# Will this change to a Trainium2 kernel pass its check?

The kernel runs 3 model parts in a row (granite350, mixerl, yuan) on the 8 cores of one Trainium2 chip. It is written with Tile and Bass and kept as a source tree under src/, which a build step joins into one file. The check builds it, runs it in the instruction-level simulator with the race detector on, and compares the outputs with a reference. The source before the change passes.

## The change

~~~diff
--- a/src/granite350/attention.py
+++ b/src/granite350/attention.py
@@ -9,10 +9,10 @@
 def run(S, nc, k):
     m, c, ar = k.g, k.consts, k.arena
     k.attn = st = State()
+    warm.keep(S, nc, k, 6, 8)
     for q, mark in enumerate(keys.turn(S, nc, k, 0, 4)):
         st.ready[q] = [mark]
     warm.keep(S, nc, k, 6, 6)
-    rotated = (S.pool, S.pool.mark(query.combine(nc.gpsimd, k, 1)))
     st.vx_ready = keys.values(S, nc, k)
     for t in scores.ORDER:
         scores.unit(S, nc, k, 0, t)
@@ -22,25 +22,30 @@
     for kv in range(4):
         units = [lambda t=t: scores.unit(S, nc, k, kv + 1, t) for t in scores.ORDER]
         if kv == 0:
-            between = units + nothing + [lambda: scores.rows(S, nc, k, 1)]
+            between = nothing + units + [lambda: (scores.rows(S, nc, k, 1), project(S, nc, k))]
         elif kv == 1:
-            between = [lambda: second(S, nc, k, rotated)] + units + [lambda: scores.rows(S, nc, k, 2)]
+            between = [lambda: turn(S, nc, k)] + units + [lambda: scores.rows(S, nc, k, 2)]
         elif kv == 2:
             between = units + nothing + [lambda: scores.rows(S, nc, k, 3)]
         else:
             between = nothing + [lambda: flip(S, nc, k, 0)] + 4 * nothing
         probs.head(S, nc, k, kv, between)
     nc.scalar.preload_act_table(ACT.Silu)
-    S.leave(S.pe, m.kall, m.kT, m.qT, m.mrow, m.vx, m.qr, m.mixN, c.ident, c.mask, c.maskT, c.zeros, *m.p)
+    S.leave(S.pe, m.hT, k.stream.tiles["w_q1"], m.kall, m.kT, m.qT, m.mrow, m.vx, m.qr, m.mixN, c.ident, c.mask, c.maskT, c.zeros, *m.p)
     S.leave(S.act, m.kT, m.qT, *m.p)
-    S.leave(S.dve, m.kT, m.qT, m.mrow, m.mixN, m.mixT, m.small)
+    S.leave(S.dve, m.kT, m.qT, m.mrow, m.mixN, m.mixT, m.small, m.rope_a, m.rope_b, k.cos, k.sin)
     S.leave(S.pool, m.qr, m.rope_a, m.rope_b)
-def second(S, nc, k, rotated):
+def project(S, nc, k):
+    st = k.attn
+    S.pe.wait(S.dve, st.max_done[6])
+    st.rotated = query.second(S, nc, k, 1)
+    st.bank1 = S.dve.n
+def turn(S, nc, k):
     st = k.attn
     S.pe.wait(S.dve, st.max_done[7])
     marks = keys.turn(S, nc, k, 1, 0)
-    marks += [query.turn(S, nc, k, kv, kv, rotated) for kv in (2, 3)]
-    st.ready[2] = st.ready[3] = marks
+    marks += [query.turn(S, nc, k, kv, kv, st.rotated) for kv in (2, 3)]
+    st.ready[2] = st.ready[3] = [*marks, (S.dve, st.bank1)]
 def flip(S, nc, k, kp):
     m, c, st = k.g, k.consts, k.attn
     S.pe.wait(S.dve, st.max_done[15])
--- a/src/granite350/mixout.py
+++ b/src/granite350/mixout.py
@@ -7,16 +7,16 @@
     m, c, ar, st = k.g, k.consts, k.arena, k.attn
     S.pe.wait(S.act, st.exp_done[19])
     done = []
-    for kp in range(2):
-        wo = k.stream.tiles[f"w_o{kp}"]
-        if kp:
+    for kp, n in ((0, 0), (1, None), (0, 1), (1, 0), (1, 1)):
+        if n is None:
             flip(S, nc, k, 1)
+            continue
         for mark in st.mix_ready[kp]:
             S.pe.wait(*mark)
-        for n in range(2):
-            for g in range(4):
-                last = nc.tensor.matmul(ar.bank(4 + n), lhsT=m.mixT[:, kp, g, :], rhs=wo[:, g, 512 * n : 512 * n + 512], start=kp + g == 0, stop=kp == 1 and g == 3)
-            done += [S.pe.mark(last)] * kp
+        wo = k.stream.tiles[f"w_o{kp}"]
+        for g in range(4):
+            last = nc.tensor.matmul(ar.bank(4 + n), lhsT=m.mixT[:, kp, g, :], rhs=wo[:, g, 512 * n : 512 * n + 512], start=kp + g == 0, stop=kp == 1 and g == 3)
+        done += [S.pe.mark(last)] * kp
     S.leave(S.pe, *[k.stream.tiles[f"w_o{n}"] for n in range(2)])
     rows, flips = [], []
     for n in range(2):
--- a/src/granite350/plan.py
+++ b/src/granite350/plan.py
@@ -46,8 +46,9 @@
     for q, n in enumerate(("w_k", "w_v")):
         kv.append((w[n].rearrange("(h p k) n -> p h (k n)", h=2, k=4), lambda t, q=q: t[:, q].rearrange("p (h k) n -> p h (k n)", h=2)))
     stream.add("wkv", [128, 2, 8, 256], kv)
-    for h in range(2):
-        stream.add(f"w_q{h}", [128, 4, 1024], [(rows("w_q", h), lambda t: t[:])])
+    for n in range(2):
+        parts = [(rows("w_q", h, slice(512 * n, 512 * n + 512)), lambda t, h=h: t[:, 4 * h : 4 * h + 4, :]) for h in range(2)]
+        stream.add(f"w_q{n}", [128, 8, 512], parts)
     wo = w["w_o"].rearrange("(kp kv g e) n -> kp kv e g n", kp=2, kv=2, g=4)
     for kp in range(2):
         stream.add(f"w_o{kp}", [128, 4, 1024], [(wo[kp, kv], lambda t, kv=kv: t[64 * kv : 64 * kv + 64]) for kv in range(2)])
--- a/src/granite350/query.py
+++ b/src/granite350/query.py
@@ -1,31 +1,28 @@
 from src.common import transpose, warm
+from src.common.matmul import accumulate
 from src.common.types import BF
 from src.granite350 import rope
-def project(S, nc, k):
+def first(S, nc, k):
     m, ar = k.g, k.arena
-    done = {}
-    for h in range(2):
-        wq = k.stream.tiles[f"w_q{h}"]
-        for i in range(4):
-            for n in range(2):
-                last = nc.tensor.matmul(ar.bank(n), lhsT=m.hT[:, 4 * h + i, :], rhs=wq[:, i, 512 * n : 512 * n + 512], start=h + i == 0, stop=h == 1 and i == 3)
-                if h == 1 and i == 3:
-                    done[n] = S.pe.mark(last)
-    warm.keep(S, nc, k, 5, 12)
-    S.dve.wait(S.pe, done[0])
-    S.dve.settle(products(nc, k, 0))
+    S.dve.wait(S.pe, project(S, nc, k, 0, 0))
+    warm.keep(S, nc, k, 5, 16)
+    S.dve.settle(products(nc, k, 0, 0))
     ready = (S.dve, S.dve.mark(combine(nc.vector, k, 0)))
     for kv in range(2):
         turn(S, nc, k, kv, 6 + kv, ready)
-    S.dve.wait(S.pe, done[1])
-    S.dve.mark(products(nc, k, 1))
-    k.consts.turn_rows(S, nc, ar.bank(4))
-    S.leave(S.pe, m.hT, m.qr, k.consts.ident, k.consts.zeros, ar.pairs[0], ar.pairs[2], ar.pairs[3], *[k.stream.tiles[f"w_q{n}"] for n in range(2)])
-    S.leave(S.dve, m.rope_a, m.rope_b, m.qr, m.qT, m.small, k.cos, k.sin, k.consts.cols, ar.pairs[0], ar.pairs[2], ar.pairs[3])
+    S.leave(S.pe, m.hT, m.qr, k.consts.ident, k.consts.zeros, ar.pairs[0], ar.pairs[2], ar.pairs[3], k.stream.tiles["w_q0"])
+    S.leave(S.dve, m.rope_a, m.rope_b, m.qr, m.qT, m.small, k.cos, k.sin, ar.pairs[0], ar.pairs[3])
     S.leave(S.act, m.qT, ar.pairs[3])
-def products(nc, k, n):
+def second(S, nc, k, bank):
+    S.dve.wait(S.pe, project(S, nc, k, 1, bank))
+    S.pool.wait(S.dve, S.dve.mark(products(nc, k, 1, bank)))
+    return S.pool, S.pool.mark(combine(nc.gpsimd, k, 1))
+def project(S, nc, k, n, bank):
+    wq = k.stream.tiles[f"w_q{n}"]
+    return accumulate(S, nc, k.arena.bank(bank), [(k.g.hT[:, i, :], wq[:, i, :]) for i in range(8)])
+def products(nc, k, n, bank):
     half = slice(512 * n, 512 * n + 512)
-    return rope.products(nc, k, k.arena.bank(n), k.g.rope_a[:, half], k.g.rope_b[:, half])
+    return rope.products(nc, k, k.arena.bank(bank), k.g.rope_a[:, half], k.g.rope_b[:, half])
 def combine(eng, k, n):
     half = slice(512 * n, 512 * n + 512)
     return rope.combine(eng, k.g.qr[:, half], k.g.rope_a[:, half], k.g.rope_b[:, half])
--- a/src/mixerl/channels.py
+++ b/src/mixerl/channels.py
@@ -6,11 +6,12 @@
 def norm(S, nc, k, tiles):
     m, c, ar = k.m, k.consts, k.arena
     stats = {j: m.small[:, 16 * j : 16 * j + 16] for j in tiles}
+    power = {}
     for j in tiles:
         S.pool.wait(S.dve, norms.mean_var(S, nc, m.x2full[:, :, j, :], stats[j]))
-    var = m.small[:, 16 * tiles[0] : 16 * tiles[-1] + 16].rearrange("p (j s) -> p j s", s=16)[:, :, 13]
-    S.dve.wait(S.pool, norms.rsqrt(S, nc, var, var, 1.0, C.EPS, c.half[:].broadcast_to((128, len(tiles)))))
+        power[j] = norms.rsqrt(S, nc, stats[j][:, 13:14], stats[j][:, 13:14], 1.0, C.EPS, c.half[:])
     for j in tiles:
+        S.dve.wait(S.pool, power[j])
         h = S.dve.mark(norms.apply(nc, m.hj[j][:].rearrange("p (c f) -> p c f", c=8), m.x2full[:, :, j, :], stats[j]))
         S.pe.wait(S.dve, h)
         out = ar.bank(NORM_BANKS[j]).bitcast(BF)
--- a/src/schedule.py
+++ b/src/schedule.py
@@ -57,23 +57,24 @@
         rows = (nc.sync, c.raw, k.sems["rows"], list(c.row_loads()))
         own = [(nc.sync, tile, k.sems[n], [(tile[:], src[:].unsqueeze(0).broadcast_to((128, 128)))]) for n, (tile, src) in k.rows.items()]
         cos, sin = (front.own_rows(k, n, t) for n, t in (("cos", k.cos), ("sin", k.sin)))
-        k.stream.batch(gains[0], front.own_rows(k, "x", g.x), "wkv", cos, sin, "w_q1", gains[1], rows, *own)
+        k.stream.batch(gains[0], front.own_rows(k, "x", g.x), "wkv", cos, sin, "w_q0")
         with k.beats.section("granite_front") as S:
             front.run(S, nc, k)
         ex.send(g.kall[:], g.kr[:], repeat="R (j i) f -> S (R i) j f", sizes={"i": 16})
         ex.send(g.vall[:], g.v[:], repeat="R (j i) f -> S (R i) j f", sizes={"i": 16})
         with k.beats.section("granite_query") as S:
-            query.project(S, nc, k)
-        k.stream.batch("y_in1", behind=(g.kall, g.vall))
+            query.first(S, nc, k)
+        k.stream.batch("w_q1", "w_o1", gains[1], rows, *own, "y_in1", behind=(g.kall, g.vall))
         with k.beats.section("granite_own") as S:
             attention.run(S, nc, k)
             mixout.run(S, nc, k)
             mlp.own(S, nc, k)
         ex.pair(g.xr[:], g.xo[:])
         k.stream.batch("y_in3")
-        fold(k, 0, 2, "pool")
         with k.beats.section("granite_other") as S:
             mlp.carry(k)
+            S.act.wait(S.dve, c.turn_rows(S, nc, k.arena.bank(3)))
+            yuan_fold.run(S, nc, k, (0, 1), S.pool, nc.gpsimd)
             mlp.hidden(S, nc, k, 1, lambda: yuan_fold.run(S, nc, k, (2, 3), S.dve, nc.vector))
             mlp.down(S, nc, k)
         ex.pair(g.got[:], g.part[:])
@@ -103,7 +104,7 @@
         with k.beats.section("mixer_second_up") as S:
             channels.second_up(S, nc, k)
         fold(k, 7, 8, "dve")
-        waiting(k, 6, 16)
+        waiting(k, 6, 40)
         with k.beats.section("mixer_output0") as S:
             output.run(S, nc, k, 0)
         ex.send(flat(m.y1[0]), m.y1o[0][:].rearrange("p j f -> p (j f)"), repeat="R p f -> S p R f")
~~~

## Review

The diff moves w_q1 from the first stream batch to one that sits behind g.kall and g.vall, and reads hT and w_q1 later, in granite_own. The hunk of src/granite350/plan.py reshapes w_q0 and w_q1: where are hT, rope_a, rope_b, kall, vall and the streamed weights placed, and which of them share bytes?

~~~text
$ cat -n src/granite350/plan.py | sed -n '1,75p'
1	from types import SimpleNamespace
2	from src.common.arena import RECV
3	from src.common.types import BF, F32
4	ORDER = "(h p k) -> p h k"
5	def tensors(ar):
6	    def at(cell, name, shape, dtype=BF, at=0):
7	        return ar.cell(cell, "g_" + name, shape, dtype, at)
8	    return SimpleNamespace(
9	        x=at("x", "x", [128, 1024]),
10	        y0=at("y0", "y0", [128, 1024]),
11	        hT=at("hT", "hT", [128, 8, 128]),
12	        rope_a=at("rope_a", "rope_a", [128, 1024], F32),
13	        rope_b=at("rope_b", "rope_b", [128, 1024], F32),
14	        kr=at("kr", "kr", [128, 256]),
15	        v=at("v", "v", [128, 256]),
16	        qr=at("qr", "qr", [128, 1024]),
17	        vx=at("vx", "vx", [128, 8, 4, 65]),
18	        kT=at("kT", "kT", [128, 4, 8, 128]),
19	        qT=at("qT", "qT", [128, 4, 8, 4, 16]),
20	        p=[at("p", f"p{i}", [128, 512], at=1024 * i) for i in range(4)],
21	        mixT=at("mixT", "mixT", [128, 2, 4, 128]),
22	        mixN=at("mixN", "mixN", [128, 2, 4, 2, 64]),
23	        small=at("small", "small", [128, 64], F32),
24	        mrow=at("small", "mrow", [128, 16], at=256),
25	        junk0=at("mixT", "junk0", [128, 1024]),
26	        x1=at("rope_a", "x1", [128, 1024], F32),
27	        hidT=at("rope_b", "hidT", [128, 4, 4, 128]),
28	        x1b=at("qr", "x1b", [128, 1024]),
29	        xs=at("xs", "xs", [128, 1024]),
30	        xo=at("xo", "xo", [128, 1026]),
31	        sg=[at("p", f"sg{i}", [128, 512], F32, 2048 * i) for i in range(2)],
32	        hid=[at("mixN", f"hid{i}", [128, 512], at=1024 * i) for i in range(2)],
33	        junk=at("qT", "junk", [128, 1024]),
34	        part=at("part", "part", [128, 1024]),
35	        xr=ar.place("g_xr", [128, 1026], BF, RECV + 36352),
36	        got=ar.place("g_got", [128, 1024], BF, RECV + 36352 + 2080),
37	        kall=ar.place("g_kall", [128, 8, 256], BF, RECV),
38	        vall=ar.place("g_vall", [128, 8, 256], BF, RECV + 4096),
39	    )
40	def tile(x, t):
41	    return x.rearrange("p (h c k) -> p h k c", h=2, k=4)[:, t // 4, t % 4, :]
42	def loads(stream, w):
43	    def rows(name, h, cols=slice(0, 1024)):
44	        return w[name].rearrange("(h p k) n -> p h k n", h=2, k=4)[:, h, :, cols]
45	    kv = []
46	    for q, n in enumerate(("w_k", "w_v")):
47	        kv.append((w[n].rearrange("(h p k) n -> p h (k n)", h=2, k=4), lambda t, q=q: t[:, q].rearrange("p (h k) n -> p h (k n)", h=2)))
48	    stream.add("wkv", [128, 2, 8, 256], kv)
49	    for h in range(2):
50	        stream.add(f"w_q{h}", [128, 4, 1024], [(rows("w_q", h), lambda t: t[:])])
51	    wo = w["w_o"].rearrange("(kp kv g e) n -> kp kv e g n", kp=2, kv=2, g=4)
52	    for kp in range(2):
53	        stream.add(f"w_o{kp}", [128, 4, 1024], [(wo[kp, kv], lambda t, kv=kv: t[64 * kv : 64 * kv + 64]) for kv in range(2)])
54	    for name in ("w_gate", "w_up"):
55	        for h in range(2):
56	            stream.add(f"{name}{h}", [128, 4, 1024], [(rows(name, h), lambda t: t[:])])
57	    down = w["w_down"].rearrange("(f p k) n -> f p k n", f=2, k=4)
58	    for f in range(2):
59	        stream.add(f"w_down{f}", [128, 4, 1024], [(down[f], lambda t: t[:])])
~~~

Lines 9 to 34 put each tile in a named cell: x1 shares cell rope_a and hidT shares rope_b. Lines 35 to 38 place xr, got, kall and vall at offsets from RECV, kall at RECV itself and vall 4096 bytes on; lines 7 and 48 to 50 leave the bytes of the cells and streamed weights to ar.cell and stream.add. Where are cell, place, stream.add and batch defined, and who calls batch?

~~~text
$ grep -rnE 'def (cell|place|add|batch|bank|leave|settle|mark|wait|turn_rows|keep|accumulate|own_rows|rsqrt|send)\b|stream\.(batch|add)\(|turn_rows|Stream\(' src
src/schedule.py:41:    k.stream = Stream(ar, tc)
src/schedule.py:60:        k.stream.batch(gains[0], front.own_rows(k, "x", g.x), "wkv", cos, sin, "w_q1", gains[1], rows, *own)
src/schedule.py:67:        k.stream.batch("y_in1", behind=(g.kall, g.vall))
src/schedule.py:73:        k.stream.batch("y_in3")
src/schedule.py:80:        k.stream.batch("y_in7")
src/schedule.py:99:        k.stream.batch("y_down2", behind=(m.x2full,))
src/common/warm.py:1:def keep(S, nc, k, bank, count):
src/common/section.py:4:    def mark(self, inst):
src/common/section.py:8:    def settle(self, inst):
src/common/section.py:11:    def wait(self, line, n):
src/common/section.py:29:    def leave(self, line, *tensors):
src/common/arena.py:20:    def place(self, name, shape, dtype, offset):
src/common/arena.py:22:    def cell(self, cell, name, shape, dtype, at=0, wide=False):
src/common/arena.py:29:    def bank(self, i):
src/common/stream.py:9:    def add(self, name, shape, parts):
src/common/stream.py:11:    def batch(self, *items, behind=()):
src/common/consts.py:51:    def turn_rows(self, S, nc, bank):
src/common/matmul.py:1:def accumulate(S, nc, out, pairs, first=True, last=True):
src/common/exchange.py:8:    def send(self, out, src, **pattern):
src/common/norms.py:7:def rsqrt(S, nc, out, in_, scale, eps, half):
src/granite350/query.py:22:    k.consts.turn_rows(S, nc, ar.bank(4))
src/granite350/front.py:7:def own_rows(k, name, tile):
src/granite350/plan.py:48:    stream.add("wkv", [128, 2, 8, 256], kv)
src/granite350/plan.py:50:        stream.add(f"w_q{h}", [128, 4, 1024], [(rows("w_q", h), lambda t: t[:])])
src/granite350/plan.py:53:        stream.add(f"w_o{kp}", [128, 4, 1024], [(wo[kp, kv], lambda t, kv=kv: t[64 * kv : 64 * kv + 64]) for kv in range(2)])
src/granite350/plan.py:56:            stream.add(f"{name}{h}", [128, 4, 1024], [(rows(name, h), lambda t: t[:])])
src/granite350/plan.py:59:        stream.add(f"w_down{f}", [128, 4, 1024], [(down[f], lambda t: t[:])])
src/build.py:181:    def place(name):
src/mixerl/plan.py:32:    stream.add("m_tok", [128, 3072], tok)
src/mixerl/plan.py:33:    stream.add("m_up", [128, 8, 512], [(w["w_c0up"].rearrange("(p k) n -> p k n", p=128), lambda t: t[:])])
src/mixerl/plan.py:34:    stream.add("m_down", [128, 4, 1024], [(w["w_c0down"].rearrange("(k p) n -> p k n", p=128), lambda t: t[:])])
src/yuan/plan.py:34:        stream.add(f"y_in{i}", [128, 4, C.OWN], parts)
src/yuan/plan.py:40:        stream.add(f"y_down{i}", [128, 2, C.DIM], parts)
~~~

The result shows batch at line 11 and add at line 9 of src/common/stream.py, with calls at lines 60, 67, 73, 80 and 99 of src/schedule.py. Line 60 names w_q1 where the change names w_q0, and line 67 gains w_q1 and w_o1 ahead of y_in1. How does batch treat a name, which queue carries it, what does behind wait for, and how are slots allotted?

~~~text
$ cat -n src/common/stream.py | sed -n '1,40p'
1	from src.common.arena import SLOT, SLOTS
2	from src.common.types import BF
3	RINGS = 16
4	class Stream:
5	    def __init__(self, arena, tc):
6	        self.tc, self.nc, self.arena, self.n, self.batches = tc, tc.nc, arena, 0, 0
7	        self.sems = [tc.alloc_semaphore(f"ring{i}") for i in range(RINGS)]
8	        self.plan, self.tiles = [], {}
9	    def add(self, name, shape, parts):
10	        self.plan.append((name, shape, parts))
11	    def batch(self, *items, behind=()):
12	        self.batches += 1
13	        done = {}
14	        with self.tc.tile_critical(name=f"stream{self.batches}", done=done):
15	            if behind:
16	                self.nc.sync.keepalive_nop([self.nc.sync.lower_ap(b[:]) for b in behind])
17	            for item in items:
18	                for eng, tile, sem, copies in self._upto(item) if isinstance(item, str) else [item]:
19	                    for out, src in copies:
20	                        eng.dma_start(out=out, in_=src).then_inc(sem, 16)
21	                    done.setdefault((sem, 16 * len(copies)), []).extend([tile[:], *(b[:] for b in behind)])
22	                    behind = ()
23	    def _upto(self, last):
24	        name = None
25	        while name != last:
26	            name, shape, parts = self.plan[self.n]
27	            tile = self.tiles[name] = self.arena.place(name, shape, BF, SLOT * (self.n % SLOTS))
28	            yield self.nc.sync, tile, self.sems[self.n % RINGS], [(part(tile), src) for src, part in parts]
29	            self.n += 1
~~~

The grep pointed to cell, place and bank at lines 20 to 29 of src/common/arena.py, and line 2 of src/granite350/plan.py imports RECV from there. Where do the cells rope_a, hT and the receive area lie, and do the bytes of the streamed ring of weights meet any of them?

~~~text
$ cat -n src/common/arena.py | sed -n '1,50p'
1	from src.common.types import F32, U8
2	SLOT, SLOTS = 8192, 13
3	RING, CONST, RECV, WORK = 0, 106496, 110592, 163328
4	END = 212832
5	CELLS = dict(
6	    x=2048, y0=2048, hT=2048, rope_a=4096, rope_b=4096, kr=512, v=512, qr=2048, vx=4160, kT=8192, qT=4096, p=4096,
7	    mixT=2048, mixN=2048, small=512, small2=512, xs=2080, xo=2080, part=2048,
8	)
9	class Arena:
10	    def __init__(self, nc, stack):
11	        self.nc = nc
12	        self.base = -(-nc.sbuf_base // 32) * 32
13	        stack.enter_context(nc.sbuf_tensor("arena", [128, END], U8))
14	        at, self.cells = WORK, {}
15	        for name, size in CELLS.items():
16	            self.cells[name] = (at, at + size)
17	            at += size
18	        assert at <= END, at
19	        self.pairs = [nc.alloc_psum_tensor(f"pair{i}", [128, 1024], F32) for i in range(4)]
20	    def place(self, name, shape, dtype, offset):
21	        return self.nc.alloc_sbuf_tensor_at(name, list(shape), dtype, offset=self.base + offset)
22	    def cell(self, cell, name, shape, dtype, at=0, wide=False):
23	        a, b = self.cells[cell]
24	        size = 4 if dtype == F32 else 2
25	        for d in shape[1:]:
26	            size *= d
27	        assert wide or a + at + size <= b, (name, at, size)
28	        return self.place(name, shape, dtype, a + at)
29	    def bank(self, i):
30	        return self.pairs[i // 2][:, 512 * (i % 2) : 512 * (i % 2) + 512]
31	class Region:
32	    def __init__(self, arena, start, end):
33	        self.arena, self.at, self.end = arena, start, end
34	    def __call__(self, name, shape, dtype, size):
35	        n = size
36	        for d in shape[1:]:
37	            n *= d
38	        t = self.arena.place(name, shape, dtype, self.at)
39	        self.at += -(-n // 32) * 32
40	        assert self.at <= self.end, (name, self.at, self.end)
41	        return t
~~~

Stream.batch turns a name into the planned items not yet loaded up to it on nc.sync, puts each in slot n modulo 13 of 8192 bytes with semaphore n modulo 16, and hangs the behind tiles on the first item; the ring ends at byte 106496, below RECV at 110592 and WORK at 163328, so it meets neither cells nor receive area. Both the order of the plan and the late rows and gains matter. In src/schedule.py, what order do the plan items have, and who reads gains, rows and own?

~~~text
$ cat -n src/schedule.py | sed -n '22,101p'
22	def setup(tc, ins, stack):
23	    nc = tc.nc
24	    k = SimpleNamespace(nc=nc)
25	    k.arena = ar = Arena(nc, stack)
26	    k.w = {n.removeprefix("granite350_"): v for n, v in ins.items() if n.startswith("granite350_")}
27	    mw = {n.removeprefix("mixerl_"): v for n, v in ins.items() if n.startswith("mixerl_")}
28	    yw = {n.removeprefix("yuan_"): v for n, v in ins.items() if n.startswith("yuan_")}
29	    k.pid_sp, k.pid_pool = nc.sync.partition_id(), nc.gpsimd.partition_id()
30	    k.g, k.m, k.y = granite_plan.tensors(ar), mixer_plan.tensors(ar), yuan_plan.tensors(ar)
31	    region = Region(ar, CONST, RECV)
32	    k.consts = c = Consts(region, granite_config.BIG)
33	    k.cos, k.sin = region("cos", [128, 32], BF, 2), region("sin", [128, 32], BF, 2)
34	    k.g_t, k.b_t, k.b_dn = (region(n, [128, 128], BF, 2) for n in ("g_t", "b_t", "b_dn"))
35	    k.b_c16 = region("b_c16", [128, 8], BF, 2)
36	    k.rows = {"g_t": (k.g_t, mw["g_t0"]), "b_t": (k.b_t, mw["b_t0"]), "b_dn": (k.b_dn, mw["b_c0down"])}
37	    k.g_a, k.g_m = (c.gain(k.w[n], granite_plan.ORDER) for n in ("g_a", "g_m"))
38	    k.g_c, k.b_c = (c.gain(mw[n], "(p k) -> p k") for n in ("g_c0", "b_c0"))
39	    k.b_tu, k.b_td, k.b_up, k.g_y = (c.turned(v) for v in (mw["b_tu0"], mw["b_td0"], mw["b_c0up"], yw["g_m"]))
40	    k.ss1, k.r1, k.ss2, k.r2 = (k.g.small[:, i : i + 1] for i in range(4))
41	    k.stream = Stream(ar, tc)
42	    granite_plan.loads(k.stream, k.w)
43	    mixer_plan.loads(k.stream, mw)
44	    yuan_plan.loads(k.stream, yw)
45	    k.beats = Beats(tc)
46	    k.sems = {n: tc.alloc_semaphore(f"in_{n}") for n in ("x", "cos", "sin", "gains", "late", "rows", *k.rows)}
47	    return k
48	def run(tc, ins, outs):
49	    nc = tc.nc
50	    with ExitStack() as stack:
51	        k = setup(tc, ins, stack)
52	        g, m, y, c = k.g, k.m, k.y, k.consts
53	        buffers = [g.kall, g.vall, g.xr, g.got, m.xt, m.ht, m.x2full, *m.got, *m.y1, *y.got, y.y0, *y.y2]
54	        stack.enter_context(tc.manual_schedule())
55	        ex = Exchange(tc, stack, buffers, 16)
56	        gains = [(eng, c.gains[i], k.sems[n], list(c.gain_loads(2 * i, 2 * i + 2))) for i, (eng, n) in enumerate(((nc.scalar, "gains"), (nc.sync, "late")))]
57	        rows = (nc.sync, c.raw, k.sems["rows"], list(c.row_loads()))
58	        own = [(nc.sync, tile, k.sems[n], [(tile[:], src[:].unsqueeze(0).broadcast_to((128, 128)))]) for n, (tile, src) in k.rows.items()]
59	        cos, sin = (front.own_rows(k, n, t) for n, t in (("cos", k.cos), ("sin", k.sin)))
60	        k.stream.batch(gains[0], front.own_rows(k, "x", g.x), "wkv", cos, sin, "w_q1", gains[1], rows, *own)
61	        with k.beats.section("granite_front") as S:
62	            front.run(S, nc, k)
63	        ex.send(g.kall[:], g.kr[:], repeat="R (j i) f -> S (R i) j f", sizes={"i": 16})
64	        ex.send(g.vall[:], g.v[:], repeat="R (j i) f -> S (R i) j f", sizes={"i": 16})
65	        with k.beats.section("granite_query") as S:
66	            query.project(S, nc, k)
67	        k.stream.batch("y_in1", behind=(g.kall, g.vall))
68	        with k.beats.section("granite_own") as S:
69	            attention.run(S, nc, k)
70	            mixout.run(S, nc, k)
71	            mlp.own(S, nc, k)
72	        ex.pair(g.xr[:], g.xo[:])
73	        k.stream.batch("y_in3")
74	        fold(k, 0, 2, "pool")
75	        with k.beats.section("granite_other") as S:
76	            mlp.carry(k)
77	            mlp.hidden(S, nc, k, 1, lambda: yuan_fold.run(S, nc, k, (2, 3), S.dve, nc.vector))
78	            mlp.down(S, nc, k)
79	        ex.pair(g.got[:], g.part[:])
80	        k.stream.batch("y_in7")
81	        with k.beats.section("granite_rest") as S:
82	            mlp.rest(S, nc, k)
83	        with k.beats.section("granite_output") as S:
84	            mlp.output(S, nc, k)
85	        early = slice(0, granite_config.EARLY)
86	        ex.send(m.xt[:], g.y0[early, :], rearrange="R (j i) (S f) -> S (R i) j f", sizes={"i": 16})
87	        with k.beats.section("mixer_hand") as S:
88	            hand.run(S, nc, k)
89	        ex.send(m.ht[:], m.hn[early, :], rearrange="R (j i) (S f) -> S (R i) j f", sizes={"i": 16})
90	        with k.beats.section("mixer_wait") as S:
91	            mixer_fold.run(S, nc, k)
92	            between(S, nc, k)
93	        fold(k, 4, 5, "dve")
94	        with k.beats.section("mixer_tokens") as S:
95	            tokens.run(S, nc, k)
96	        ex.send(m.x2full[:].rearrange("p c j f -> p c (j f)"), m.x2b[:].rearrange("p j f -> p (j f)"), repeat="R p f -> S p R f")
97	        fold(k, 5, 7, "dve")
98	        waiting(k, 6, 40)
99	        k.stream.batch("y_down2", behind=(m.x2full,))
100	        with k.beats.section("mixer_channels") as S:
101	            channels.first(S, nc, k)
~~~

Setup adds the granite items as n 0 to 10 and then the mixer and yuan items; three adds for the mixer (m_tok, m_up, m_down) would make y_in0 n=14 and y_in1 n=15, and 15 modulo 13 is slot 2, where w_q1 (n=2) lies. Line 67 would then load both in one batch. Readers of gains, rows and own stay open. Do the loops around stream.add keep that numbering?

~~~text
$ grep -rnE '^def loads|^ *stream\.add|^    for i in |^    for i, |tiles\[f?"(w_q|y_in|m_)' src
src/common/reduce.py:4:    for i, part in enumerate(parts):
src/common/matmul.py:3:    for i, (lhsT, rhs) in enumerate(pairs):
src/common/norms.py:10:    for i in range(2):
src/granite350/query.py:8:        wq = k.stream.tiles[f"w_q{h}"]
src/granite350/query.py:23:    S.leave(S.pe, m.hT, m.qr, k.consts.ident, k.consts.zeros, ar.pairs[0], ar.pairs[2], ar.pairs[3], *[k.stream.tiles[f"w_q{n}"] for n in range(2)])
src/granite350/probs.py:12:    for i, pack in enumerate(PACKS):
src/granite350/plan.py:42:def loads(stream, w):
src/granite350/plan.py:48:    stream.add("wkv", [128, 2, 8, 256], kv)
src/granite350/plan.py:50:        stream.add(f"w_q{h}", [128, 4, 1024], [(rows("w_q", h), lambda t: t[:])])
src/granite350/plan.py:53:        stream.add(f"w_o{kp}", [128, 4, 1024], [(wo[kp, kv], lambda t, kv=kv: t[64 * kv : 64 * kv + 64]) for kv in range(2)])
src/granite350/plan.py:56:            stream.add(f"{name}{h}", [128, 4, 1024], [(rows(name, h), lambda t: t[:])])
src/granite350/plan.py:59:        stream.add(f"w_down{f}", [128, 4, 1024], [(down[f], lambda t: t[:])])
src/mixerl/tokens.py:7:    w = k.stream.tiles["m_tok"]
src/mixerl/tokens.py:17:    for i in range(4):
src/mixerl/plan.py:27:def loads(stream, w):
src/mixerl/plan.py:32:    stream.add("m_tok", [128, 3072], tok)
src/mixerl/plan.py:33:    stream.add("m_up", [128, 8, 512], [(w["w_c0up"].rearrange("(p k) n -> p k n", p=128), lambda t: t[:])])
src/mixerl/plan.py:34:    stream.add("m_down", [128, 4, 1024], [(w["w_c0down"].rearrange("(k p) n -> p k n", p=128), lambda t: t[:])])
src/mixerl/channels.py:24:    w = k.stream.tiles["m_up"]
src/mixerl/channels.py:36:    w = k.stream.tiles["m_down"]
src/mixerl/channels.py:39:    for i, j in enumerate(group):
src/mixerl/channels.py:55:    S.leave(S.pe, m.hT, m.gc, c.ident, k.stream.tiles["m_up"], k.stream.tiles["m_down"], *ar.pairs, *m.hj)
src/mixerl/channels.py:63:    S.leave(S.pe, m.hT, m.gc, k.stream.tiles["m_up"], *ar.pairs[0:2])
src/mixerl/channels.py:70:    S.leave(S.pe, m.gc, k.stream.tiles["m_down"], ar.pairs[2])
src/mixerl/fold.py:4:    w = k.stream.tiles["m_up"]
src/mixerl/fold.py:13:    for i in range(8):
src/yuan/plan.py:27:def loads(stream, w):
src/yuan/plan.py:28:    for i in range(8):
src/yuan/plan.py:34:        stream.add(f"y_in{i}", [128, 4, C.OWN], parts)
src/yuan/plan.py:35:    for i in range(3):
src/yuan/plan.py:40:        stream.add(f"y_down{i}", [128, 2, C.DIM], parts)
src/yuan/fold.py:3:    for i in blocks:
src/yuan/fold.py:4:        w = k.stream.tiles[f"y_in{i}"]
src/yuan/hidden.py:8:    w = [k.stream.tiles[f"y_in{i}"] for i in range(8)]
~~~

The loops show y_in0 to y_in7 after the three mixer adds, so y_in1 is n=15 in slot 2, and the new line 67 writes w_q1 and y_in1 to the same bytes in one batch, before granite_own reads w_q1. What does tile_critical order between its own DMAs, and between them and later readers, when a done map is given?

~~~text
$ grep -rnE 'tile_critical|keepalive_nop|def manual_schedule' lib/concourse
(library or docs, not printed)
~~~

The definition of tile_critical and of the done map is still sought, following line 14 of src/common/stream.py; the pages on Tile may say how a block orders its DMAs against one another. Which page and lines describe critical blocks, and races between DMAs to the same bytes?

~~~text
$ grep -rnE 'tile_critical|critical' docs
(library or docs, not printed)
~~~

The grep in docs pointed to line 118 of docs/trainium-docs/programming-models/02-tile.md: Tile itself puts no waits between the instructions of a critical block's body. Nothing so far shows what done does at entry and for aliases. How are two aliased tiles on the same bytes in one block ordered, and what makes later readers of w_q1 wait?

~~~text
$ cat -n docs/trainium-docs/programming-models/02-tile.md | sed -n '116,165p'
(library or docs, not printed)
~~~

By line 118 the two DMAs in one body, w_q1 on ring2 and y_in1 on ring15, get no wait from Tile between them. Lines 151 to 164 give Tile's share alone. What do the following lines leave to the kernel, in particular for two DMAs of one queue to the same bytes?

~~~text
$ cat -n docs/trainium-docs/programming-models/02-tile.md | sed -n '165,200p'
(library or docs, not printed)
~~~

Whether the simulator treats two DMAs issued by one engine as ordered is still open. At line 20 of src/common/stream.py, nc.sync starts both. Which lines in docs speak of the race detector and of DMAs in one queue?

~~~text
$ grep -rnE '[Rr]ace detect|detect_race|same (DMA )?(queue|ring).*(order|race)|DMAs? .*(same|one) (queue|engine).*(order|race|overlap)|out of order' docs
(library or docs, not printed)
~~~

The last results left the order of a body to the kernel, and pointed to lines 423 to 425 of 05-dma-engines.md: two DMAs that share a queue and an SDMA engine begin in sequence, but the later one may complete while writes of the earlier one are still under way. So slot 2 is unguarded; late gains, rows and own stay open. The attention hunk puts project behind max_done[6], in bank 1. Which unit of scores sets max_done[6], and in which bank, so that its wait frees bank 1 and exists by then?

~~~text
$ cat -n src/granite350/scores.py | sed -n '1,60p'
1	from src.common.types import ALU, AX
2	ORDER = (3, 2, 1, 0)
3	def unit(S, nc, k, kv, t):
4	    m, c, st = k.g, k.consts, k.attn
5	    u, turn = 4 * kv + t, 4 * kv + ORDER.index(t)
6	    pair, n = k.arena.pairs[turn % 2], 256 * (t + 1)
7	    S.pe.wait(S.dve, st.max_done.get(turn - 2, 0))
8	    for mark in st.ready[kv]:
9	        S.pe.wait(*mark)
10	    lhsT = m.qT[:, kv, 2 * t : 2 * t + 2].rearrange("p j g i -> p (j g i)")
11	    keys = m.kT[:, kv].rearrange("p b t -> p (b t)")
12	    for a in range(0, n, 512):
13	        b = min(a + 512, n)
14	        nc.tensor.matmul(pair[:, a:b], lhsT=lhsT, rhs=keys[:, a:b], start=True, stop=b < n)
15	    diag = pair[:, 256 * t : n]
16	    last = nc.tensor.matmul(diag, lhsT=c.ident[:], rhs=c.mask[:].rearrange("p b t -> p (b t)"), start=False, stop=True)
17	    S.dve.wait(S.pe, S.pe.mark(last))
18	    inst = nc.vector.tensor_reduce(m.mrow[:, u : u + 1], pair[:, 0:n], axis=AX.X, op=ALU.max, negate=True)
19	    st.max_done[turn] = S.dve.mark(inst)
20	def rows(S, nc, k, kv):
21	    m, c, st = k.g, k.consts, k.attn
22	    out = k.arena.bank(6 + kv % 2)[0:1, :]
23	    S.pe.wait(*st.bank_free.get(kv, (S.dve, 0)))
24	    S.pe.wait(S.dve, st.max_done[4 * kv + 3])
25	    for t in range(4):
26	        u = 4 * kv + t
27	        last = nc.tensor.matmul(out[:, 128 * t : 128 * t + 128], lhsT=m.mrow[:, u : u + 1], rhs=c.ident[:], start=True, stop=True)
28	    S.act.wait(S.pe, S.pe.mark(last))
29	    st.rows_done[kv] = S.act.mark(nc.scalar.copy(m.qT[64:65, kv].rearrange("p j g i -> p (j g i)"), out))
~~~

The scores lines show that turn 6 uses pairs[0], that max_done[6] is its reduction, and that it exists once the four units of kv 1 have been traced. So project waits for the right banks, and turn 8 waits on ready[2], which carries bank1. Slot 2 of the ring remains unguarded. Does the check report the two unordered DMA writes there?

## Verdict

1. The change ends the first batch at w_q0 and loads w_q1 in the second, which runs on to y_in1; w_q1 is read later, in granite_own.
2. Plan order (schedule.py 42-44; the three plan files): granite n=0-10, m_tok 11, m_up 12, m_down 13, y_in0 14, y_in1 15. stream.py 27 places n at SLOT * (n % 13): w_q1 (n=2) and y_in1 (15 - 13 = 2) share slot 2.
3. Before, w_q1 came in the first batch and was read in granite_query, ahead of the second batch, so y_in1 waited at the body's edge for those reads.
4. Now both DMAs stand in one tile_critical body (stream.py 14-20), on ring2 and ring15, with no wait between them. By 02-tile.md the order inside a body is left to the kernel, and by 05-dma-engines.md being on one queue does not make an earlier DMA's writes finish before those of a later one. The two writes to slot 2 are therefore unordered, and nothing holds y_in1 back until project has read w_q1. This weighs most: a data race is likely reported first, ahead of wrong values.
5. Bank 1: project waits for max_done[6], which is turn 6 on pairs[0] (scores.py 5-7, 19); turn 8 waits for bank1 through ready[2]. This use against the score units is closed; the transposes in turn were not read.
6. Open, weighed lower: late gains, rows and own; turn_rows in bank 3; the mixout order; the per-tile rsqrt; the leave lists.

Forecast: data race.

## The check

~~~text
tile_stack_granite350_mixerl_yuan.py: 37 modules, 1280 lines
E   concourse.bass_interp.WorkerRaceCondition: Worker process crashed during simulation: 1 (exit code 1), 2 (exit code 1), 3 (exit code 1), 4 (exit code 1), 5 (exit code 1), 6 (exit code 1), 7 (exit code 1), 8 (exit code 1)
E   Worker 1 raised bass_rust.RaceCondition: Single-core race (core 0)
E   WRITE(timed_kernel/y_in1_420) without proper synchronization with prior op WRITE(timed_kernel/w_q1_378) that updates ring2 to 16, but this WRITE only waited on ring2 >= 0. Both are SDMA packets (numbered per (queue, engine) ring, over the whole run, in the order their producers registered them): prior is packets on HWDGE queue of SP (qSPDynamicHW) engines 0,1,2,3,4,5,6,7,8,9,10,11,12,13,14,15 (#7 on engine 0); current is packets on HWDGE queue of SP (qSPDynamicHW) engines 0,1,2,3,4,5,6,7,8,9,10,11,12,13,14,15 (#36 on engine 0): same ring (engine 0), but no packet from #7 up to (not including) #36 carries DMB or WB, and a bit on the later packet itself orders nothing before it. Remedy: DMB or WB on the earlier packet (or one between them) if the producer can set it, else wait the earlier DMA's semaphore before issuing the later one.
E   Prior Instruction I-379 :  SP DMACopy wait:S[DMAHOSTGEN0_88]>=16 out=[dt.bfloat16@timed_kernel/w_q1_378_set:[[4096, 128], [512, 4], [1, 512]]] in=[dt.bfloat16@granite350_w_q_set+512:[[1024, 512], [1, 1], [1, 512]]] queue=qSPDynamicHW mode=Copy oob_is_err=True cce_op=AluOpType.bypass single_packet=False ant_dge_precooked=False  update:S[ring2]+=16 layer=timed_kernel
E   Current Instruction I-421 :  SP DMACopy out=[dt.bfloat16@timed_kernel/y_in1_420_set:[[2752, 128], [1, 688]]] in=[dt.bfloat16@yuan_w_gate_set+88064:[[688, 128], [1, 688]]] queue=qSPDynamicHW mode=Copy oob_is_err=True cce_op=AluOpType.bypass single_packet=False ant_dge_precooked=True  update:S[ring15]+=16 layer=timed_kernel
E   Prior WRITE AP: PhysicalAccessPattern(ap=[[4096, 128], [512, 4], [1, 512]], offset=0, dtype=dt.bfloat16, dynamic_ap_info=None, memref='timed_kernel/w_q1_378', memsetref='timed_kernel/w_q1_378_set', shape_register=None, bass_ap=None)
E   Current WRITE AP: PhysicalAccessPattern(ap=[[2752, 128], [1, 688]], offset=0, dtype=dt.bfloat16, dynamic_ap_info=None, memref='timed_kernel/y_in1_420', memsetref='timed_kernel/y_in1_420_set', shape_register=None, bass_ap=None)
E   Shadow view of prior WRITE:211
E   Shadow view of current WRITE:299
E   Prior Instruction Traceback:
E     File "test_sim_stack_granite350_mixerl_yuan.py", line 1161, in test_tile_stack_granite350_mixerl_yuan
E       _rtest()
E     File "test_sim_stack_granite350_mixerl_yuan.py", line 867, in test_tile_stack_granite350_mixerl_yuan
E       _ret = tile_stack_granite350_mixerl_yuan_kernel(tc, ins, outs)
E     File "src/main.py:11, in tile_stack_granite350_mixerl_yuan_kernel
E       schedule__run(tc, ins, outs)
E     File "src/schedule.py:67, in schedule__run
E       k.stream.batch("w_q1", "w_o1", gains[1], rows, *own, "y_in1", behind=(g.kall, g.vall))
E     File "src/common/stream.py:20, in batch
E       eng.dma_start(out=out, in_=src).then_inc(sem, 16)
E   Current Instruction Traceback:
E     File "test_sim_stack_granite350_mixerl_yuan.py", line 1161, in test_tile_stack_granite350_mixerl_yuan
E       _rtest()
E     File "test_sim_stack_granite350_mixerl_yuan.py", line 867, in test_tile_stack_granite350_mixerl_yuan
E       _ret = tile_stack_granite350_mixerl_yuan_kernel(tc, ins, outs)
E     File "src/main.py:11, in tile_stack_granite350_mixerl_yuan_kernel
E       schedule__run(tc, ins, outs)
E     File "src/schedule.py:67, in schedule__run
E       k.stream.batch("w_q1", "w_o1", gains[1], rows, *own, "y_in1", behind=(g.kall, g.vall))
E     File "src/common/stream.py:20, in batch
E       eng.dma_start(out=out, in_=src).then_inc(sem, 16)
E   caused by RuntimeError: in instruction I-421: OpDebugInfo(OpDebugInfoData { op_name: None, tensorizer_id: None, filename: Some("tile_stack_granite350_mixerl_yuan.py"), lineno: Some(202), bass_funcname: Some("common_stream__Stream.batch"), kernel_name: Some("test_tile_stack_granite350_mixerl_yuan:timed_kernel"), 
E   (The other workers' errors are in this exception's `raised`, and on stderr.)
1 failed
~~~

## Finding the cause

The check confirmed the race: y_in1 on ring15 overwrites w_q1 on ring2 in one body at line 67 of src/schedule.py. Before y_in1 moves behind granite_own, the open hazards on rows, own and cols deserve a look. Which lines use c.raw, c.cols, turn_rows, the gains, g_t, b_t, b_dn and the turned columns?

~~~text
$ grep -rnE '\.raw\b|\.cols\b|turn_rows|\.g_t\b|\.b_t\b|\.b_dn\b|\.b_tu|\.b_td|\.b_up|k\.g_y|k\.g_c|k\.b_c\b|k\.g_m|k\.g_a|c\.gains|\.gains\b' src
src/schedule.py:34:    k.g_t, k.b_t, k.b_dn = (region(n, [128, 128], BF, 2) for n in ("g_t", "b_t", "b_dn"))
src/schedule.py:36:    k.rows = {"g_t": (k.g_t, mw["g_t0"]), "b_t": (k.b_t, mw["b_t0"]), "b_dn": (k.b_dn, mw["b_c0down"])}
src/schedule.py:37:    k.g_a, k.g_m = (c.gain(k.w[n], granite_plan.ORDER) for n in ("g_a", "g_m"))
src/schedule.py:38:    k.g_c, k.b_c = (c.gain(mw[n], "(p k) -> p k") for n in ("g_c0", "b_c0"))
src/schedule.py:39:    k.b_tu, k.b_td, k.b_up, k.g_y = (c.turned(v) for v in (mw["b_tu0"], mw["b_td0"], mw["b_c0up"], yw["g_m"]))
src/schedule.py:56:        gains = [(eng, c.gains[i], k.sems[n], list(c.gain_loads(2 * i, 2 * i + 2))) for i, (eng, n) in enumerate(((nc.scalar, "gains"), (nc.sync, "late")))]
src/schedule.py:57:        rows = (nc.sync, c.raw, k.sems["rows"], list(c.row_loads()))
src/schedule.py:76:            S.act.wait(S.dve, c.turn_rows(S, nc, k.arena.bank(3)))
src/common/consts.py:13:        self.raw = region("raw", [32, 128], BF, 2)
src/common/consts.py:14:        self.gains = [region(f"gains{i}", [128, 16], BF, 2) for i in range(2)]
src/common/consts.py:15:        self.cols = region("cols", [128, 64], F32, 4)
src/common/consts.py:19:        self.gain_parts.append((self.gains[i // 2][:, 8 * (i % 2) : 8 * (i % 2) + 8], src.rearrange(order, p=128, k=8 if "h" not in order else 4)))
src/common/consts.py:20:        return self.cols[:, 8 * i : 8 * i + 8]
src/common/consts.py:24:        return self.cols[:, 32 + at : 32 + at + n]
src/common/consts.py:30:            yield self.raw[a:b, :], src.rearrange("(k p) -> k p", p=128)
src/common/consts.py:51:    def turn_rows(self, S, nc, bank):
src/common/consts.py:54:        S.dve.wait(S.pe, S.pe.mark(nc.tensor.transpose(out, self.raw[0:n, :], self.ident[0:n, 0:n])))
src/common/consts.py:55:        nc.vector.tensor_copy(self.cols[:, 16:32], self.gains[1][:])
src/common/consts.py:56:        done = S.dve.settle(nc.vector.tensor_copy(self.cols[:, 32 : 32 + n], out))
src/common/consts.py:57:        S.leave(S.pe, self.raw)
src/common/consts.py:58:        S.leave(S.dve, self.gains[1])
src/granite350/front.py:20:    S.dve.settle(nc.vector.tensor_copy(c.cols[:, 0:16], c.gains[0][:]))
src/granite350/front.py:32:        gain = k.g_a[:, 4 * h : 4 * h + 4].unsqueeze(2).broadcast_to((128, 4, 128))
src/granite350/front.py:54:    S.leave(S.dve, m.hT, m.kr, m.rope_a, m.rope_b, m.vx, m.qT, m.kT, m.small, c.cols, c.gains[0], c.mask, c.zeros, k.cos, k.sin, *ar.pairs[0:3])
src/granite350/mixout.py:33:        gain = k.g_m[:, 4 * n : 4 * n + 4].unsqueeze(2).broadcast_to((128, 4, 128))
src/granite350/mixout.py:48:    S.leave(S.dve, m.xs, m.x, m.x1, m.x1b, c.cols)
src/mixerl/tokens.py:4:    for vec, op in ((k.g_t, ALU.mult), (k.b_t, ALU.add)):
src/mixerl/tokens.py:15:        gelu.append(S.act.mark(nc.scalar.activation(m.gt[:, n, :], out, ACT.Gelu_apprx_tanh, bias=k.b_tu[:, n : n + 1])))
src/mixerl/tokens.py:25:        last = nc.vector.scalar_tensor_tensor(m.x2b[:, j, :], ar.bank(4 + j)[:, 0:128], k.b_td[:, j : j + 1], m.xt[:, j, :], op0=ALU.add, op1=ALU.add)
src/mixerl/tokens.py:29:        last = nc.vector.scalar_tensor_tensor(m.x2[:, j, :], ar.bank(4 + j)[:, 0:128], k.b_td[:, j : j + 1], m.xt[:, j, :], op0=ALU.add, op1=ALU.add)
src/mixerl/tokens.py:31:    S.dve.mark(nc.vector.tensor_tensor(m.x2[:], m.x2[:], k.b_dn[:].unsqueeze(1).broadcast_to((128, 3, 128)), op=ALU.add))
src/mixerl/tokens.py:33:    S.leave(S.act, m.gt, k.consts.cols, *ar.pairs[0:2])
src/mixerl/tokens.py:34:    S.leave(S.dve, m.ht, m.xt, m.x2, k.consts.cols, k.g_t, k.b_t, k.b_dn, *ar.pairs[2:4])
src/mixerl/channels.py:34:        k.gelu_done.append(S.act.mark(nc.scalar.activation(m.gc[:, n, cols], out, ACT.Gelu_apprx_tanh, bias=m.b_up[:, n : n + 1])))
src/mixerl/channels.py:57:    S.leave(S.act, m.hT, m.gc, m.b_up, m.part[0], *ar.pairs)
src/mixerl/channels.py:65:    S.leave(S.act, m.gc, m.b_up, *ar.pairs[0:2])
src/mixerl/fold.py:5:    bias = S.dve.mark(nc.vector.tensor_copy(k.b_c16[:], k.b_c))
src/mixerl/fold.py:12:    nc.vector.tensor_tensor(m.b_up[:], out, k.b_up, op=ALU.add)
src/mixerl/fold.py:14:        last = nc.vector.tensor_scalar(w[:, i, :], w[:, i, :], k.g_c[:, i : i + 1], None, op0=ALU.mult)
src/mixerl/fold.py:17:    S.leave(S.dve, w, k.b_c16, m.b_up, k.consts.cols, ar.pairs[3])
(45 lines in all)
~~~

Slot 2 is to be freed before y_in1 is written, so the leave calls of granite_own matter: line 29 of src/common/section.py defines leave. How do mark, wait and leave turn into the done map?

~~~text
$ cat -n src/common/section.py | sed -n '1,70p'
1	class Line:
2	    def __init__(self, eng, sem):
3	        self.eng, self.sem, self.n, self.met = eng, sem, 0, {}
4	    def mark(self, inst):
5	        inst.then_inc(self.sem, 1)
6	        self.n += 1
7	        return self.n
8	    def settle(self, inst):
9	        self.wait(self, self.mark(inst))
10	        return self.n
11	    def wait(self, line, n):
12	        if n > self.met.get(line, 0):
13	            self.eng.wait_ge(line.sem, n)
14	            self.met[line] = n
15	class Section:
16	    def __init__(self, tc, sems, name):
17	        self.tc, self.name, self.done = tc, name, {}
18	        nc = tc.nc
19	        self.pe, self.act, self.dve, self.pool = (Line(e, s) for e, s in zip((nc.tensor, nc.scalar, nc.vector, nc.gpsimd), sems))
20	    def __enter__(self):
21	        self.body = self.tc.tile_critical(name=self.name, done=self.done)
22	        self.body.__enter__()
23	        return self
24	    def __exit__(self, *exc):
25	        for line in (self.pe, self.act, self.dve, self.pool):
26	            if line.n:
27	                self.done.setdefault((line.sem, line.n), [])
28	        return self.body.__exit__(*exc)
29	    def leave(self, line, *tensors):
30	        if line.n:
31	            self.done.setdefault((line.sem, line.n), []).extend(t[:] for t in tensors)
32	class Beats:
33	    def __init__(self, tc):
34	        self.tc, self.k = tc, 0
35	        self.sets = [[tc.alloc_semaphore(f"{e}{i}") for e in ("pe", "act", "dve", "pool")] for i in range(2)]
36	    def section(self, name):
37	        self.k += 1
38	        return Section(self.tc, self.sets[self.k % 2], name)
~~~

The changed hunk calls turn_rows in bank 3 from granite_other, and line 51 of src/common/consts.py defines it. Which engines does it use, what does it return, and which tiles does it read and write?

~~~text
$ cat -n src/common/consts.py | sed -n '1,66p'
1	import concourse.bass as bass
2	from src.common.types import ALU, BF, F32
3	class Consts:
4	    def __init__(self, region, big):
5	        self.big = big
6	        self.ident = region("ident", [128, 128], BF, 2)
7	        self.ident32 = region("ident32", [128, 128], F32, 4)
8	        self.tri = region("tri", [128, 128], BF, 2)
9	        self.maskT = region("maskT", [128, 2, 128], BF, 2)
10	        self.mask = region("mask", [128, 2, 128], BF, 2)
11	        self.half = region("half", [128, 1], F32, 4)
12	        self.zeros = region("zeros", [128, 256], BF, 2)
13	        self.raw = region("raw", [32, 128], BF, 2)
14	        self.gains = [region(f"gains{i}", [128, 16], BF, 2) for i in range(2)]
15	        self.cols = region("cols", [128, 64], F32, 4)
16	        self.gain_parts, self.row_parts = [], []
17	    def gain(self, src, order):
18	        i = len(self.gain_parts)
19	        self.gain_parts.append((self.gains[i // 2][:, 8 * (i % 2) : 8 * (i % 2) + 8], src.rearrange(order, p=128, k=8 if "h" not in order else 4)))
20	        return self.cols[:, 8 * i : 8 * i + 8]
21	    def turned(self, src):
22	        at, n = sum(b - a for a, b, _ in self.row_parts), src.shape[0] // 128
23	        self.row_parts.append((at, at + n, src))
24	        return self.cols[:, 32 + at : 32 + at + n]
25	    def gain_loads(self, a, b):
26	        for dst, src in self.gain_parts[a:b]:
27	            yield dst.rearrange("p (h k) -> p h k", h=2) if len(src.shape) == 3 else dst, src
28	    def row_loads(self):
29	        for a, b, src in self.row_parts:
30	            yield self.raw[a:b, :], src.rearrange("(k p) -> k p", p=128)
31	    def build(self, S, nc, pid):
32	        p, g, big = S.pool, nc.gpsimd, self.big
33	        p.settle(g.memset(self.ident[:], 0.0))
34	        ident = p.mark(g.affine_select(out=self.ident[:], in_=self.ident[:], compare_op=ALU.not_equal, fill=1.0, base=0, pattern=[[-1, 128]], channel_multiplier=1))
35	        g.memset(self.half[:], -0.5)
36	        g.memset(self.maskT[:, 0, :], 0.0)
37	        p.settle(g.memset(self.tri[:], 0.0))
38	        g.memset(self.maskT[:, 1, :], big)
39	        p.settle(g.affine_select(out=self.tri[:], in_=self.tri[:], compare_op=ALU.is_ge, fill=big, base=0, pattern=[[1, 128]], channel_multiplier=-1))
40	        own = self.tri[:, bass.ds(pid * 16, 16)].unsqueeze(1).broadcast_to((128, 4, 16))
41	        for b in range(2):
42	            mask = g.tensor_copy(self.maskT[:, b, 64 * b : 64 * b + 64].rearrange("p (g i) -> p g i", g=4), own)
43	        return ident, p.settle(mask)
44	    def turn_masks(self, S, nc, bank, mask):
45	        out = bank.bitcast(BF)[:, 0:256]
46	        S.pe.wait(S.pool, mask)
47	        for b in range(2):
48	            last = nc.tensor.transpose(out[:, 128 * b : 128 * b + 128], self.maskT[:, b, :], self.ident[:])
49	        S.dve.wait(S.pe, S.pe.mark(last))
50	        return S.dve.mark(nc.vector.tensor_copy(self.mask[:].rearrange("p b t -> p (b t)"), out))
51	    def turn_rows(self, S, nc, bank):
52	        n = self.row_parts[-1][1]
53	        out = bank.bitcast(BF)[:, 0:n]
54	        S.dve.wait(S.pe, S.pe.mark(nc.tensor.transpose(out, self.raw[0:n, :], self.ident[0:n, 0:n])))
55	        nc.vector.tensor_copy(self.cols[:, 16:32], self.gains[1][:])
56	        done = S.dve.settle(nc.vector.tensor_copy(self.cols[:, 32 : 32 + n], out))
57	        S.leave(S.pe, self.raw)
58	        S.leave(S.dve, self.gains[1])
59	        return done
~~~

Lines 3 and 4 of src/yuan/fold.py read y_in blocks, and the changed granite_other folds blocks 0 and 1 on Pool. If y_in1 moves into the batch at the y_in3 line, its readers must come later in the source. Which lines of src call fold, yuan_fold.run or batch, and in which order?

~~~text
$ grep -rnE 'yuan_fold|fold\(k|stream\.batch|section\("' src
src/schedule.py:17:from src.yuan import fold as yuan_fold
src/schedule.py:60:        k.stream.batch(gains[0], front.own_rows(k, "x", g.x), "wkv", cos, sin, "w_q0")
src/schedule.py:61:        with k.beats.section("granite_front") as S:
src/schedule.py:65:        with k.beats.section("granite_query") as S:
src/schedule.py:67:        k.stream.batch("w_q1", "w_o1", gains[1], rows, *own, "y_in1", behind=(g.kall, g.vall))
src/schedule.py:68:        with k.beats.section("granite_own") as S:
src/schedule.py:73:        k.stream.batch("y_in3")
src/schedule.py:74:        with k.beats.section("granite_other") as S:
src/schedule.py:77:            yuan_fold.run(S, nc, k, (0, 1), S.pool, nc.gpsimd)
src/schedule.py:78:            mlp.hidden(S, nc, k, 1, lambda: yuan_fold.run(S, nc, k, (2, 3), S.dve, nc.vector))
src/schedule.py:81:        k.stream.batch("y_in7")
src/schedule.py:82:        with k.beats.section("granite_rest") as S:
src/schedule.py:84:        with k.beats.section("granite_output") as S:
src/schedule.py:88:        with k.beats.section("mixer_hand") as S:
src/schedule.py:91:        with k.beats.section("mixer_wait") as S:
src/schedule.py:94:        fold(k, 4, 5, "dve")
src/schedule.py:95:        with k.beats.section("mixer_tokens") as S:
src/schedule.py:98:        fold(k, 5, 7, "dve")
src/schedule.py:100:        k.stream.batch("y_down2", behind=(m.x2full,))
src/schedule.py:101:        with k.beats.section("mixer_channels") as S:
src/schedule.py:104:        with k.beats.section("mixer_second_up") as S:
src/schedule.py:106:        fold(k, 7, 8, "dve")
src/schedule.py:108:        with k.beats.section("mixer_output0") as S:
src/schedule.py:111:        with k.beats.section("mixer_second_down") as S:
src/schedule.py:115:        with k.beats.section("yuan_hidden") as S:
src/schedule.py:119:        with k.beats.section("mixer_output1") as S:
src/schedule.py:142:def fold(k, a, b, line):
src/schedule.py:143:    with k.beats.section(f"yuan_fold{a}") as S:
src/schedule.py:144:        yuan_fold.run(S, k.nc, k, range(a, b), getattr(S, line), getattr(S, line).eng)
~~~

Leave writes the done map at the count the engine then has; fold calls stand after the y_in3 batch, at lines 77 and 78, so y_in1 may move there. turn_rows in granite_other uses bank 3, raw, ident, gains[1] and cols; whether the leave lists of mlp and the Yuan fold cover cols and ident is open. Which lines of src/granite350/mlp.py use banks, waits and leaves?

~~~text
$ grep -rnE 'def |bank\(|pairs|wait\(|leave\(|mark\(|keep\(' src/granite350/mlp.py
6:def own(S, nc, k):
9:    S.act.wait(S.pool, k.r2_ready)
10:    S.dve.wait(S.pool, k.r2_ready)
12:    S.leave(S.pe, m.xs, *[k.stream.tiles[f"{w}{h}"] for w in ("w_gate", "w_up") for h in range(2)], *ar.pairs)
13:    S.leave(S.dve, m.small, *m.hid, *m.sg, *ar.pairs)
14:    S.leave(S.act, m.small, *m.sg, *ar.pairs)
15:def carry(k):
18:def hidden(S, nc, k, b, fill=None, ready=(0, 0)):
24:            S.leave(S.pe, *[k.stream.tiles[f"{name}{h}"] for h in range(2)])
31:def _products(S, nc, k, b, q, name, rows, ready):
35:        S.pe.wait(S.dve, ready[h])
37:            out = k.arena.bank(4 * b + 2 * q + n)
40:def _silu(S, nc, k, f, mark, factor):
42:    S.act.wait(S.pe, mark)
43:    S.act.wait(S.dve, k.hid_ready.get(f - 2, 0))
44:    bank = k.arena.bank(4 * (f // 2) + f % 2)
45:    k.silu_done[f] = S.act.mark(nc.scalar.activation(m.sg[f % 2][:], bank, ACT.Silu, scale=factor))
46:def _product(S, nc, k, f, mark, factor):
48:    S.dve.wait(S.pe, mark)
49:    S.dve.wait(S.act, k.silu_done[f])
50:    S.dve.wait(S.pe, k.flip_done.get(f - 2, 0))
51:    bank = k.arena.bank(4 * (f // 2) + 2 + f % 2)
52:    k.hid_ready[f] = S.dve.mark(nc.vector.scalar_tensor_tensor(m.hid[f % 2][:], bank, factor, m.sg[f % 2][:], op0=ALU.mult, op1=ALU.mult))
53:def flip(S, nc, k, f):
55:    out = k.arena.bank(f).bitcast(BF)
56:    S.pe.wait(S.dve, k.hid_ready[f])
57:    S.pe.wait(S.act, k.silu_done[f])
61:    line.wait(S.pe, k.flip_done[f])
62:    k.hidT_ready[f] = (line, line.mark(copy(m.hidT[:, f].rearrange("p k t -> p (k t)"), out[:, 0:512])))
63:def _down(S, nc, k, b, n):
67:        S.pe.wait(*k.hidT_ready[2 * b + f])
68:        pairs = [(m.hidT[:, 2 * b + f, i, :], w[:, i, 512 * n : 512 * n + 512]) for i in range(4)]
69:        mark = accumulate(S, nc, k.arena.bank(4 + 2 * b + n), pairs, first=f == 0, last=f == 1)
71:def down(S, nc, k):
73:    S.pe.wait(S.act, k.silu_done[3])
77:    S.dve.wait(S.pe, own)
78:    S.dve.mark(nc.vector.scalar_tensor_tensor(m.x1[:, 0:512], ar.bank(4), C.RESIDUAL, m.x1[:, 0:512], op0=ALU.mult, op1=ALU.add))
81:        line.wait(S.pe, _down(S, nc, k, 1, n))
83:            S.act.mark(nc.scalar.activation(m.part[:, half], ar.bank(6 + n), ACT.Copy, scale=C.RESIDUAL))
85:            S.dve.mark(nc.vector.tensor_scalar(m.part[:, half], ar.bank(6 + n), C.RESIDUAL, None, op0=ALU.mult))
(50 lines in all)
~~~

Line 77 of src/schedule.py now runs src/yuan/fold.py on Pool for blocks 0 and 1 inside granite_other. What wait and leave does run make, and does it read cols through k.g_y?

~~~text
$ cat -n src/yuan/fold.py | sed -n '1,20p'
1	from src.common.types import ACT, ALU
2	def run(S, nc, k, blocks, line, eng):
3	    for i in blocks:
4	        w = k.stream.tiles[f"y_in{i}"]
5	        second = w[:, 2:4, :].rearrange("p a n -> p (a n)")
6	        first = w[:, 0:2, :].rearrange("p a n -> p (a n)")
7	        last = nc.scalar.activation(second, second, ACT.Copy, scale=k.g_y[:, 8 + i : 9 + i])
8	        if line is S.pool:
9	            last = nc.scalar.activation(first, first, ACT.Copy, scale=k.g_y[:, i : i + 1])
10	        line.wait(S.act, S.act.mark(last))
11	        if line is S.pool:
12	            line.mark(eng.tensor_tensor(first, first, second, op=ALU.add))
13	        else:
14	            line.mark(eng.scalar_tensor_tensor(first, first, k.g_y[:, i : i + 1], second, op0=ALU.mult, op1=ALU.add))
15	        S.leave(S.act, w, k.consts.cols)
16	        S.leave(line, w)
17	        if line is S.dve:
18	            S.leave(line, k.consts.cols)
~~~

The mlp lines use banks 4 to 7 for products with b=1, and bank 3 is written by flip only behind hid_ready, which follows turn_rows on DVE; the fold leaves cols. So bank 3 is closed there. Where y_in1 stands relative to ex.pair depends on its engine. Which engine does pair in src/common/exchange.py use, and would a DMA on nc.sync ahead of it hold it up?

~~~text
$ cat -n src/common/exchange.py | sed -n '1,50p'
1	from concourse import mybir
2	from concourse.replica_groups import get_cc_xor_peer_info
3	from src.common.types import ALL, I32
4	class Exchange:
5	    def __init__(self, tc, stack, buffers, count):
6	        self.tc, self.k = tc, 0
7	        self.cc = stack.enter_context(tc.collective(replica_groups=ALL, shared_outs=[b[:] for b in buffers], sems=count))
8	    def send(self, out, src, **pattern):
9	        sem = self._next()
10	        inc = self.cc.remote_dma_broadcast_einops(out, src, remote_sem=sem, **pattern)
11	        self.cc.wait_inc(sem, inc, acquire=[out])
12	    def pair(self, out, src):
13	        sem = self._next()
14	        for arm in self.tc.SwitchCoreId([mybir.EngineType.Pool], n=128):
15	            peer = get_cc_xor_peer_info(arm.logical % 128, 1)
16	            self.cc.remote_dma(out.bitcast(I32), src.bitcast(I32), remote_sem=sem, pid=peer.peer_pid, routing_id=peer.peer_routing_id, dma_engine_mask=peer.peer_dma_mask)
17	        self.cc.wait_inc(sem, bin(peer.peer_dma_mask).count("1"), acquire=[out])
18	    def gather(self, out, src):
19	        sem = self._next()
20	        for arm in self.tc.SwitchCoreId([mybir.EngineType.Pool], n=128):
21	            core = arm.logical % 128
22	            rank = core % 8
23	            if rank:
24	                peer = get_cc_xor_peer_info(core, rank)
25	                self.cc.remote_dma(out[:, rank, :], src, remote_sem=sem, pid=peer.peer_pid, routing_id=peer.peer_routing_id, dma_engine_mask=peer.peer_dma_mask)
26	            else:
27	                masks = [get_cc_xor_peer_info(core + r, r).peer_dma_mask for r in range(1, 8)]
28	                self.cc.wait_inc(sem, sum(bin(m).count("1") for m in masks), acquire=[out])
29	    def _next(self):
30	        self.k += 1
31	        return self.cc.sems[self.k - 1]
~~~

The hold of slot 2 ends at the leave of w_q1 on PE in attention, so the point where that leave stands matters for when y_in1 can start. This follows from the attention hunk. Does the leave come after the last read of w_q1 by project, and do the transposes in turn use bank 1?

~~~text
$ cat -n src/granite350/attention.py | sed -n '1,60p'
1	from src.common import transpose, warm
2	from src.common.types import ACT, BF
3	from src.granite350 import keys, probs, query, scores
4	class State:
5	    def __init__(self):
6	        self.ready, self.vx_ready, self.packs = {}, 0, 0
7	        self.max_done, self.rows_done, self.exp_done, self.values_done = {}, {}, {}, {}
8	        self.normed, self.bank_free, self.mix_ready = {}, {}, {}
9	def run(S, nc, k):
10	    m, c, ar = k.g, k.consts, k.arena
11	    k.attn = st = State()
12	    warm.keep(S, nc, k, 6, 8)
13	    for q, mark in enumerate(keys.turn(S, nc, k, 0, 4)):
14	        st.ready[q] = [mark]
15	    warm.keep(S, nc, k, 6, 6)
16	    st.vx_ready = keys.values(S, nc, k)
17	    for t in scores.ORDER:
18	        scores.unit(S, nc, k, 0, t)
19	    S.pe.wait(*st.ready[1][0])
20	    scores.rows(S, nc, k, 0)
21	    nothing = [lambda: None]
22	    for kv in range(4):
23	        units = [lambda t=t: scores.unit(S, nc, k, kv + 1, t) for t in scores.ORDER]
24	        if kv == 0:
25	            between = nothing + units + [lambda: (scores.rows(S, nc, k, 1), project(S, nc, k))]
26	        elif kv == 1:
27	            between = [lambda: turn(S, nc, k)] + units + [lambda: scores.rows(S, nc, k, 2)]
28	        elif kv == 2:
29	            between = units + nothing + [lambda: scores.rows(S, nc, k, 3)]
30	        else:
31	            between = nothing + [lambda: flip(S, nc, k, 0)] + 4 * nothing
32	        probs.head(S, nc, k, kv, between)
33	    nc.scalar.preload_act_table(ACT.Silu)
34	    S.leave(S.pe, m.hT, k.stream.tiles["w_q1"], m.kall, m.kT, m.qT, m.mrow, m.vx, m.qr, m.mixN, c.ident, c.mask, c.maskT, c.zeros, *m.p)
35	    S.leave(S.act, m.kT, m.qT, *m.p)
36	    S.leave(S.dve, m.kT, m.qT, m.mrow, m.mixN, m.mixT, m.small, m.rope_a, m.rope_b, k.cos, k.sin)
37	    S.leave(S.pool, m.qr, m.rope_a, m.rope_b)
38	def project(S, nc, k):
39	    st = k.attn
40	    S.pe.wait(S.dve, st.max_done[6])
41	    st.rotated = query.second(S, nc, k, 1)
42	    st.bank1 = S.dve.n
43	def turn(S, nc, k):
44	    st = k.attn
45	    S.pe.wait(S.dve, st.max_done[7])
46	    marks = keys.turn(S, nc, k, 1, 0)
47	    marks += [query.turn(S, nc, k, kv, kv, st.rotated) for kv in (2, 3)]
48	    st.ready[2] = st.ready[3] = [*marks, (S.dve, st.bank1)]
49	def flip(S, nc, k, kp):
50	    m, c, st = k.g, k.consts, k.attn
51	    S.pe.wait(S.dve, st.max_done[15])
52	    S.pe.wait(S.dve, st.normed[2 * kp + 1])
53	    marks = []
54	    for half, (line, copy) in enumerate(((S.act, nc.scalar.copy), (S.dve, nc.vector.tensor_copy))):
55	        bank = k.arena.bank(2 * kp + half).bitcast(BF)
56	        srcs = [m.mixN[:, kp, t].rearrange("p a e -> p (a e)") for t in (2 * half, 2 * half + 1)]
57	        line.wait(S.pe, transpose.blocks(S, nc, c.ident, [bank[:, 0:128], bank[:, 128:256]], srcs))
58	        src = bank[:, 0:256].rearrange("p (j g i) -> p g j i", j=4, g=4)
59	        out = m.mixT[:, kp].rearrange("p g (j i) -> p g j i", j=8)[:, :, 4 * half : 4 * half + 4, :]
60	        marks.append((line, line.mark(copy(out, src))))
~~~

The leave of w_q1 at line 34 follows project, so slot 2 is held until the last read; pair runs on Pool (line 14). max_done[7] is traced ahead of the products in bank 1, so turn may write bank 1 too early if keys.turn uses it. Which banks does turn in src/granite350/keys.py take for its last argument?

~~~text
$ grep -rnE .+ src/granite350/keys.py
1:from src.common import transpose
2:from src.common.types import BF
3:def turn(S, nc, k, kp, bank):
4:    m, c = k.g, k.consts
5:    bank = k.arena.bank(bank).bitcast(BF)
6:    srcs = [m.kall[:, b, 128 * kp : 128 * kp + 128] for b in range(8)]
7:    t = transpose.blocks(S, nc, c.ident, [bank[:, 128 * b : 128 * b + 128] for b in range(8)], srcs)
8:    marks = []
9:    for q, (line, copy) in enumerate(((S.act, nc.scalar.copy), (S.dve, nc.vector.tensor_copy))):
10:        line.wait(S.pe, t)
11:        dst = m.kT[0:64, 2 * kp + q].rearrange("p b t -> p (b t)")
12:        marks.append((line, line.mark(copy(dst, bank[64 * q : 64 * q + 64, :]))))
13:    return marks
14:def values(S, nc, k):
15:    m = k.g
16:    done = S.pool.mark(nc.gpsimd.tensor_copy(m.vx[:, :, :, 0:64], m.vall[:].rearrange("p j (k e) -> p j k e", k=4)))
17:    S.leave(S.pool, m.vx, m.vall)
18:    return done
~~~

keys.turn uses the one bank passed to it, bank 0 in turn of attention, so bank 1 with the products of project is not touched there; that closes the question. Can the check pass once y_in1 is loaded by a batch traced behind granite_own and ahead of ex.pair?

The message names two DMA writes from src/common/stream.py:20, both issued by src/schedule.py:67: w_q1 (I-379, ring2), then y_in1 (I-421, ring15), which waited on ring2 >= 0 only. Stream._upto places item n in slot n % 13, and w_q1 is n=2 and y_in1 n=15, so both lie in slot 2. They stand in one tile_critical body, where Tile puts no wait between DMAs, and the one queue does not order their writes. Before the change w_q1 belonged to the first batch, and granite_query had read it ahead of the batch with y_in1. The changed line 67 set the race off by naming w_q1 and y_in1 in one batch, although w_q1 is read later, in granite_own, and left on PE at src/granite350/attention.py:34.

~~~diff
--- a/src/schedule.py
+++ b/src/schedule.py
@@ -64,11 +64,12 @@
         ex.send(g.vall[:], g.v[:], repeat="R (j i) f -> S (R i) j f", sizes={"i": 16})
         with k.beats.section("granite_query") as S:
             query.first(S, nc, k)
-        k.stream.batch("w_q1", "w_o1", gains[1], rows, *own, "y_in1", behind=(g.kall, g.vall))
+        k.stream.batch("w_q1", "w_o1", gains[1], rows, *own, "y_in0", behind=(g.kall, g.vall))
         with k.beats.section("granite_own") as S:
             attention.run(S, nc, k)
             mixout.run(S, nc, k)
             mlp.own(S, nc, k)
+        k.stream.batch("y_in1")
         ex.pair(g.xr[:], g.xo[:])
         k.stream.batch("y_in3")
         with k.beats.section("granite_other") as S:
~~~

The race on slot 2 goes: y_in1 stands in its own body behind granite_own, so Tile makes its DMAs wait for the PE value at which w_q1 is left. Its readers come later in the source. The check likely passes; the mixout order and the leave lists were not read in full.

~~~text
tile_stack_granite350_mixerl_yuan.py: 37 modules, 1281 lines
Relative error of output 0 in the simulator: 1.540e-03
Relative error of output 1 in the simulator: 3.783e-03
Relative error of output 2 in the simulator: 4.907e-03
1 passed
~~~

The fix was run again with one part left out at a time (lines of the changed kernel):
- src/schedule.py:67: needed; without it: E   IndexError: list index out of range
- src/schedule.py:72: not needed, the check passes without it.

What is left of the fix, which passes:

~~~diff
--- a/src/schedule.py
+++ b/src/schedule.py
@@ -64,7 +64,7 @@
         ex.send(g.vall[:], g.v[:], repeat="R (j i) f -> S (R i) j f", sizes={"i": 16})
         with k.beats.section("granite_query") as S:
             query.first(S, nc, k)
-        k.stream.batch("w_q1", "w_o1", gains[1], rows, *own, "y_in1", behind=(g.kall, g.vall))
+        k.stream.batch("w_q1", "w_o1", gains[1], rows, *own, "y_in0", behind=(g.kall, g.vall))
         with k.beats.section("granite_own") as S:
             attention.run(S, nc, k)
             mixout.run(S, nc, k)
~~~

## Why

Line 67 of the changed src/schedule.py loads w_q1 and y_in1 in one batch, and Stream.batch issues both on nc.sync inside one tile_critical body with no wait between them; by 02-tile.md, Tile adds none there. In plan order w_q1 is item 2 and y_in1 item 15, and src/common/stream.py:27 places item n in slot n modulo 13, so both lie in slot 2. The check raised RaceCondition: the write of y_in1 had waited only on ring2 >= 0, while the write of w_q1 updates ring2 to 16. Ending that batch at y_in0 was enough for the check to pass; the y_in3 batch, behind granite_own, then loads y_in1.

In these runs, w_q1 and y_in1 raced where one batch loaded both into their common slot, and the check passed where y_in1's batch came after the section that reads w_q1.

Read before the verdict: src/granite350/plan.py:1-75, src/common/stream.py:1-40, src/common/arena.py:1-50, src/schedule.py:22-101, docs/trainium-docs/programming-models/02-tile.md:116-165, docs/trainium-docs/programming-models/02-tile.md:165-200, src/granite350/scores.py:1-60.
